# Will this change to a Trainium2 kernel pass its check?

The kernel runs 4 model parts in a row (deberta, fastc, griffin, zamba) on the 8 cores of one Trainium2 chip. It is written with Tile and Bass and kept as a source tree under src/, which a build step joins into one file. The check builds it, runs it in the instruction-level simulator with the race detector on, and compares the outputs with a reference. The source before the change passes.

## The change

~~~diff
--- a/src/deberta/attention.py
+++ b/src/deberta/attention.py
@@ -1,11 +1,14 @@
 from src.common import heads
 from src.common.norm import begin_rows
+from src.deberta import qkv
 from src.deberta.config import H, HALVES, T
-def attend(k, n):
+def attend(k, n, ws):
     pair = lambda name: (k[name + "0"], k[name + "1"])
     bias = k["cols0"][:, 12:18]
     counts = [n]
     def between(h):
+        if h == 2:
+            counts.append(qkv.queries(k, counts[-1], 1, ws, 7))
         if h == 8:
             counts.append(heads.scale(k, counts[-1], 0, H, 0, k["mix"], T))
         if h == 10:
--- a/src/deberta/qkv.py
+++ b/src/deberta/qkv.py
@@ -48,7 +48,7 @@
         nc.vector.tensor_tensor(out=k[f"keys_own{half}"][:], in0=ps, in1=bias, op=ALU.add).then_inc(k.dve, 1)
         done[(k.dve, v + 2 + half)] = [k[f"keys_own{half}"][:]]
     return p + 3, a, v + 3, g
-def queries(k, n, half, ws):
+def queries(k, n, half, ws, bank):
     p, a, v, g = n
     nc, b8 = k.nc, k["stat"][:, 56:62]
     if half == 0:
@@ -56,7 +56,7 @@
         v += 1
         nc.vector.wait_ge(k.dve, v)
     half_ready(k, WQ, half)
-    ps = by_feature(k, ws.view(FIRST + WQ, C, D), half, 0, T, 4 + half)
+    ps = by_feature(k, ws.view(FIRST + WQ, C, D), half, 0, T, bank)
     bias = b8[:, 3 * half : 3 * half + 3].unsqueeze(2).to_broadcast([128, 3, T])
     nc.vector.wait_ge(k.pe, p + 1)
     for odd in range(2):
--- a/src/deberta/sections.py
+++ b/src/deberta/sections.py
@@ -23,9 +23,8 @@
         n = build_consts(k)
         n = qkv.turn_x(k, n)
         n = qkv.keys(k, n, ws, done)
-        n = qkv.queries(k, n, 0, ws)
+        n = qkv.queries(k, n, 0, ws, 4)
         n = qkv.values(k, n, ws, done)
-        n = qkv.queries(k, n, 1, ws)
         close(k, done, n, "ident twice rev ones ones32 half cols0 stat x16 xT qz vrows vrows2 w0 w1 w2 banks0 banks1 banks2 banks3")
     for half in range(2):
         gather(k, k[f"keys{half}"][:], k[f"keys_own{half}"][:], "R p m t -> S p R m t")
@@ -37,7 +36,7 @@
             load.load_bias(k, j)
         for i in range(3, 12):
             ws.load(i, loads[i], done)
-        n = attention.attend(k, (0, 0, 0, 0))
+        n = attention.attend(k, (0, 0, 0, 0), ws)
         n = ffn.project(k, n, ws)
         f_plan.load_behind_deberta(k, ws, done, n)
         load_rows(k, k["vrows2"], g_load.rows(k) + z_load.rows(k), k.got[3])
@@ -46,6 +45,6 @@
         n = ffn.normed(k, n)
         n = f_load.turn_small(k, n)
         n = ffn.ffn(k, n, ws)
-        close(k, done, n, plan.MAIN + " " + f_plan.PREPARED + " ident rev ones half cols0 stat banks0 banks1 banks2 banks3")
+        close(k, done, n, plan.MAIN + " xT " + f_plan.PREPARED + " ident rev ones half cols0 stat banks0 banks1 banks2 banks3")
     return signal(k, [k[name] for name in "pos0 pos1 pos2 pos3 row_bo row_bdown row_gm row_bm".split()])
 
--- a/src/fastc/plan.py
+++ b/src/fastc/plan.py
@@ -51,6 +51,7 @@
     return out
 def load_behind_deberta(k, ws, done, n):
     nc, parts = k.nc, loads(k.ins)
+    nc.sync.wait_ge(k.pe, 1)
     for i in range(3):
         ws.load(FIRST + i, parts[i], done)
     nc.sync.wait_ge(k.pe, n[0])
~~~

## Review

The change moves the half-1 queries from the section of qkv into attend, with PSUM bank 7. This opens src/deberta/attention.py: what does attend call with between(h), and which banks and counts does attend use there?

~~~text
$ cat -n src/deberta/attention.py | sed -n '1,60p'
1	from src.common import heads
2	from src.common.norm import begin_rows
3	from src.deberta.config import H, HALVES, T
4	def attend(k, n):
5	    pair = lambda name: (k[name + "0"], k[name + "1"])
6	    bias = k["cols0"][:, 12:18]
7	    counts = [n]
8	    def between(h):
9	        if h == 8:
10	            counts.append(heads.scale(k, counts[-1], 0, H, 0, k["mix"], T))
11	        if h == 10:
12	            counts.append(heads.turn_back(k, counts[-1], H, 0, k["mix"], k["mixT"], k["rev"], bias, T))
13	    def pos(h):
14	        if h in (3, 6, 9):
15	            k.nc.vector.wait_ge(k.got[4 + h // 3], 48)
16	        return k[f"pos{h // 3}"][0:T, h % 3, :]
17	    heads.attend(k, 0, H, pair("keys"), pair("values"), k["qz"], pair("p"), pair("pt"), pair("s"), pos, T, between)
18	    for i, (lo, w) in enumerate(HALVES):
19	        begin_rows(k, k.bank(i)[0:T, 0:w], k["x16"][0:T, lo : lo + w], k["row_bo"][:, lo : lo + w], k["ident"])
20	    n = heads.scale(k, counts[-1], 0, H, 1, k["mix"], T)
21	    return heads.turn_back(k, n, H, 1, k["mix"], k["mixT"], k["rev"], bias, T)
~~~

This opens src/deberta/qkv.py: which engines, tiles, waits and increments does queries use?

~~~text
$ cat -n src/deberta/qkv.py | sed -n '1,80p'
1	from concourse import mybir
2	from src.deberta.config import C, D, EDGE, FIRST, OWN, T, WK, WQ, WV
3	ALU = mybir.AluOpType
4	VECTORS = 54
5	def turn_x(k, n):
6	    p, a, v, g = n
7	    nc, ps = k.nc, k.bank16(7)[:, 0 : C * T]
8	    nc.tensor.wait_ge(k.pool, g)
9	    nc.tensor.wait_ge(k.got[0], 48)
10	    for c in range(C):
11	        mm = nc.tensor.transpose(ps[:, c * T : c * T + T], k["x16"][0:T, c * 128 : c * 128 + 128], k["ident"][0:T, 0:T])
12	    mm.then_inc(k.pe, 1)
13	    nc.vector.wait_ge(k.pe, p + 1)
14	    nc.vector.tensor_copy(out=k["xT"][:], in_=ps.rearrange("p (c t) -> p c t", t=T)).then_inc(k.dve, 1)
15	    return p + 1, a, v + 1, g
16	def turn_vectors(k, p):
17	    nc, cols = k.nc, k.bank16(6)[:, 0:VECTORS]
18	    nc.tensor.wait_ge(k.got[1], 96)
19	    nc.tensor.transpose(cols, k["vrows"][0:VECTORS, :], k["ident"][0:VECTORS, 0:VECTORS]).then_inc(k.pe, 1)
20	    nc.vector.wait_ge(k.pe, p + 1)
21	    nc.vector.tensor_copy(out=k["cols0"][:, 0:VECTORS], in_=cols).then_inc(k.dve, 1)
22	def by_feature(k, w, half, lo, n, bank):
23	    ps = k.bank(bank)[:, 0 : 3 * n].rearrange("p (m t) -> p m t", t=n)
24	    for m in range(3):
25	        for c in range(C):
26	            f = (3 * half + m) * 128
27	            mm = k.nc.tensor.matmul(ps[:, m, :], lhsT=w[:, c, f : f + 128], rhs=k["xT"][:, c, lo : lo + n], start=c == 0, stop=c == C - 1)
28	    mm.then_inc(k.pe, 1)
29	    return ps
30	def half_ready(k, load, half):
31	    k.nc.tensor.wait_ge(k.got[8 + 2 * load + half], 16)
32	def load(k, ws, load, half, src):
33	    f = slice(384 * half, 384 * half + 384)
34	    dst = ws.view(FIRST + load, C, D)[:, :, f]
35	    k.nc.sync.dma_start(out=dst, in_=src[:, f].rearrange("(c p) n -> p c n", p=128)).then_inc(k.got[8 + 2 * load + half], 16)
36	def keys(k, n, ws, done):
37	    p, a, v, g = n
38	    nc = k.nc
39	    nc.tensor.wait_ge(k.dve, v)
40	    for half in range(2):
41	        half_ready(k, WK, half)
42	        ps = by_feature(k, ws.view(FIRST + WK, C, D), half, EDGE, OWN, half)
43	        if half == 0:
44	            turn_vectors(k, p + 1)
45	            nc.vector.wait_ge(k.dve, v + 1)
46	        bias = k["cols0"][:, 3 * half : 3 * half + 3].unsqueeze(2).to_broadcast([128, 3, OWN])
47	        nc.vector.wait_ge(k.pe, p + 1 + 2 * half)
48	        nc.vector.tensor_tensor(out=k[f"keys_own{half}"][:], in0=ps, in1=bias, op=ALU.add).then_inc(k.dve, 1)
49	        done[(k.dve, v + 2 + half)] = [k[f"keys_own{half}"][:]]
50	    return p + 3, a, v + 3, g
51	def queries(k, n, half, ws):
52	    p, a, v, g = n
53	    nc, b8 = k.nc, k["stat"][:, 56:62]
54	    if half == 0:
55	        nc.vector.tensor_scalar(out=b8, in0=k["cols0"][:, 6:12], scalar1=0.125, scalar2=None, op0=ALU.mult).then_inc(k.dve, 1)
56	        v += 1
57	        nc.vector.wait_ge(k.dve, v)
58	    half_ready(k, WQ, half)
59	    ps = by_feature(k, ws.view(FIRST + WQ, C, D), half, 0, T, 4 + half)
60	    bias = b8[:, 3 * half : 3 * half + 3].unsqueeze(2).to_broadcast([128, 3, T])
61	    nc.vector.wait_ge(k.pe, p + 1)
62	    for odd in range(2):
63	        rows, first = slice(64 * odd, 64 * odd + 64), 6 * half + odd
64	        out = k["qz"][rows, first : first + 5 : 2, :]
65	        nc.vector.scalar_tensor_tensor(out=out, in0=ps[rows, :, ::-1], scalar=0.125, in1=bias[rows], op0=ALU.mult, op1=ALU.add).then_inc(k.dve, 1)
66	    return p + 1, a, v + 2, g
67	def values(k, n, ws, done):
68	    p, a, v, g = n
69	    nc, w = k.nc, ws.view(FIRST + WV, C, D)
70	    for half in range(2):
71	        f, ps = slice(384 * half, 384 * half + 384), k.bank(2 + half)[0:OWN, 0:384]
72	        half_ready(k, WV, half)
73	        for c in range(C):
74	            mm = nc.tensor.matmul(ps, lhsT=k["xT"][:, c, EDGE : EDGE + OWN], rhs=w[:, c, f], start=c == 0, stop=c == C - 1)
75	        mm.then_inc(k.pe, 1)
76	        nc.scalar.wait_ge(k.pe, p + 1 + half)
77	        nc.scalar.copy(out=k[f"values_own{half}"][0:OWN, :], in_=ps).then_inc(k.act, 1)
78	        done[(k.act, a + 1 + half)] = [k[f"values_own{half}"][:]]
79	    return p + 2, a + 2, v, g
~~~

This opens src/deberta/sections.py: how are the two sections opened and closed, and what loads are issued between them?

~~~text
$ cat -n src/deberta/sections.py | sed -n '1,60p'
1	from src.common.consts import build_consts
2	from src.common.exchange import gather, signal
3	from src.common.section import close, section
4	from src.common.vectors import load_rows
5	from src.deberta import attention, ffn, load, plan, qkv
6	from src.fastc import load as f_load
7	from src.fastc import plan as f_plan
8	from src.griffin import load as g_load
9	from src.zamba import load as z_load
10	def run(k, ws):
11	    nc, loads = k.nc, plan.loads(k.ins)
12	    with section(k, "d_keys") as done:
13	        w = [k.ins["deberta_w_" + name] for name in "kqv"]
14	        qkv.load(k, ws, 0, 0, w[0])
15	        k.pid_act, k.pid_sp = nc.scalar.partition_id(), nc.sync.partition_id()
16	        load.load_rows(k, done)
17	        nc.sync.wait_ge(k.got[0], 48)
18	        for i, half in ((0, 1), (1, 0), (2, 0), (2, 1), (1, 1)):
19	            qkv.load(k, ws, i, half, w[i])
20	        load.load_bias(k, 0)
21	        done[(k.got[4], 48)] = [k["pos0"][:]]
22	        f_load.load_small(k, done)
23	        n = build_consts(k)
24	        n = qkv.turn_x(k, n)
25	        n = qkv.keys(k, n, ws, done)
26	        n = qkv.queries(k, n, 0, ws)
27	        n = qkv.values(k, n, ws, done)
28	        n = qkv.queries(k, n, 1, ws)
29	        close(k, done, n, "ident twice rev ones ones32 half cols0 stat x16 xT qz vrows vrows2 w0 w1 w2 banks0 banks1 banks2 banks3")
30	    for half in range(2):
31	        gather(k, k[f"keys{half}"][:], k[f"keys_own{half}"][:], "R p m t -> S p R m t")
32	    for half in range(2):
33	        gather(k, k[f"values{half}"][:], k[f"values_own{half}"][0:96, :], "R (c i) f -> S (R i) c f", c=6)
34	    with section(k, "d_main") as done:
35	        nc.sync.wait_ge(k.scored, 1)
36	        for j in range(1, 4):
37	            load.load_bias(k, j)
38	        for i in range(3, 12):
39	            ws.load(i, loads[i], done)
40	        n = attention.attend(k, (0, 0, 0, 0))
41	        n = ffn.project(k, n, ws)
42	        f_plan.load_behind_deberta(k, ws, done, n)
43	        load_rows(k, k["vrows2"], g_load.rows(k) + z_load.rows(k), k.got[3])
44	        z_load.load_small(k, k.got[3])
45	        done[(k.got[3], 16 * 27)] = [k[name][:] for name in ("vrows2", "z_wdt", "z_heads")]
46	        n = ffn.normed(k, n)
47	        n = f_load.turn_small(k, n)
48	        n = ffn.ffn(k, n, ws)
49	        close(k, done, n, plan.MAIN + " " + f_plan.PREPARED + " ident rev ones half cols0 stat banks0 banks1 banks2 banks3")
50	    return signal(k, [k[name] for name in "pos0 pos1 pos2 pos3 row_bo row_bdown row_gm row_bm".split()])
~~~

The change adds a wait for k.pe to reach 1 in load_behind_deberta. This opens src/fastc/plan.py: which weight loads are behind it?

~~~text
$ cat -n src/fastc/plan.py | sed -n '1,80p'
1	from src.common.arena import BF, F32, GB, LAST, WORK
2	from src.fastc.config import BLOCKS, C, D, FF, FIRST, OWN, ROWS, T, TAPS
3	def place(k):
4	    k.place_all(LAST + 2560, [("rope", (128, 4, T), F32), ("rot", (128, 128), BF), ("fropein", (128, 2, 32), BF), ("frope4", (128, 2, 4, 32), BF)])
5	    k.place("f_rows", (128, 2, D), BF, LAST + 5248)
6	    k.place_all(GB, [*[(f"f_keys{i}", (128, 8, C // 2, OWN), BF) for i in range(2)], *[(f"f_values{i}", (128, BLOCKS, D // 2), BF) for i in range(2)], ("f_diag", (128, TAPS * C, 128), BF)])
7	    k.place("y1", (128, D), BF, LAST + 5248)
8	    end = k.place_all(WORK, OWN_TENSORS)
9	    assert end <= LAST, end - WORK
10	OWN_TENSORS = [
11	    ("fx", (128, D), BF),
12	    ("ftmp", (128, D), F32),
13	    ("fnorm", (128, D), BF),
14	    ("fhT", (128, C, T), BF),
15	    ("fhid", (128, FF // 128, T), BF),
16	    ("fraw", (128, 2, C, T), BF),
17	    ("ft1", (128, C, T), F32),
18	    ("ft2", (128, C, T), F32),
19	    ("f_qz", (128, 2 * C, T), BF),
20	    ("f_keys_own", (128, C, OWN), BF),
21	    ("f_values_own", (128, D), BF),
22	    ("fu", (128, C, T), BF),
23	    ("fu2", (128, C, T), BF),
24	    ("fsig", (128, C, T), F32),
25	    ("fmix", (128, D), BF),
26	    ("fmixT", (128, C, T), BF),
27	    ("wide_g", (128, D), F32),
28	    ("wide_b", (128, D), F32),
29	    ("f_p0", (128, 768), BF),
30	    ("f_p1", (128, 768), BF),
31	    ("f_pt0", (128, BLOCKS, T), BF),
32	    ("f_pt1", (128, BLOCKS, T), BF),
33	]
34	PREPARED = "vrows1 fropein frope4 cols1 rope rot"
35	FIRST_PART = "y0 fx fnorm fhT fhid fraw ft1 ft2 f_qz f_diag f_rows cols1 rope rot"
36	ATTENTION = "fx f_qz fmix fmixT wide_g wide_b f_p0 f_p1 f_pt0 f_pt1 f_keys0 f_keys1 f_values0 f_values1 f_rows cols1"
37	REST = "fx ftmp fnorm fhT fhid fu fu2 fsig wide_g wide_b y1 f_diag f_rows edge cols1"
38	def row(k, name):
39	    i = ROWS.index(name)
40	    at = 32 * (i % 3)
41	    return k["f_rows"][at : at + 1, i // 3, :]
42	def loads(ins):
43	    w = lambda n: ins["fastc_w_" + n]
44	    n = C * D
45	    out = [[("", 0, 1024, w("f1up")[:, 1024 * j : 1024 * j + 1024])] for j in range(2)]
46	    out += [[("", 0, D, w("f1down")[1024 * j : 1024 * j + 1024, :])] for j in range(2)]
47	    out += [[("", 0, D, w("q")[:, :]), ("", n, D, w("k")[:, :])], [("", 0, D, w("v")[:, :]), ("", n, D, w("o")[:, :])]]
48	    out += [[("", 0, 1024, w("pw1")[:, :])], [("", 0, D, w("pw2")[:, :])]]
49	    out += [[("", 0, 1024, w("f2up")[:, 1024 * j : 1024 * j + 1024])] for j in range(2)]
50	    out += [[("", 0, D, w("f2down")[1024 * j : 1024 * j + 1024, :])] for j in range(2)]
51	    return out
52	def load_behind_deberta(k, ws, done, n):
53	    nc, parts = k.nc, loads(k.ins)
54	    for i in range(3):
55	        ws.load(FIRST + i, parts[i], done)
56	    nc.sync.wait_ge(k.pe, n[0])
57	    ws.load(FIRST + 3, parts[3], done, 16)
58	    for j in range(2):
59	        nc.sync.wait_ge(k.upped, 6 * j + 6)
60	        ws.load(FIRST + 4 + j, parts[4 + j], done, 16)
61	def load_rest(k, ws, done):
62	    for i, part in enumerate(loads(k.ins)[6:]):
63	        ws.load(FIRST + 6 + i, part, done)
~~~

The lines showed attend calling heads.attend with qz and a between hook, and queries for half 1 incrementing k.pe once and k.dve twice. Hazards: bank 7 sharing, qz read before its write, the FIRST+WQ slot, k.pe counts, cleared got semaphores. Which banks, waits and hook positions does heads.attend have?

~~~text
$ cat -n src/common/heads.py | sed -n '1,80p'
1	from concourse import mybir
2	ALU = mybir.AluOpType
3	ACT = mybir.ActivationFunctionType
4	E = 64
5	N = 96
6	B = 6
7	def attend(k, q, heads, keys, values, qz, p, pt, neg, pos, T, between):
8	    nc, st = k.nc, k["stat"]
9	    per = heads // 2
10	    psum = lambda h: k.ps[h % 2][0:T, :].rearrange("p (r x) -> p r x", x=128)[:, :, 0:N]
11	    turned = lambda h: k.bank16(4 + h % 2)[:, 0 : B * T].rearrange("p (c t) -> p c t", t=T)
12	    def score(h):
13	        m, mine = h // 2, keys[h // per]
14	        for half in range(2):
15	            r = slice(4 * half, 4 * half + 4)
16	            mm = nc.tensor.matmul(psum(h)[:, r, :], lhsT=qz[:, h, :], rhs=mine[:, r, m % (per // 2), :], start=True, stop=True)
17	        mm.then_inc(k.scored, 1)
18	    def maximum(h):
19	        top = st[0:T, h : h + 1]
20	        nc.vector.wait_ge(k.scored, q + h + 1)
21	        if pos is None:
22	            op = nc.vector.tensor_reduce(out=top, in_=psum(h), axis=mybir.AxisListType.XY, op=ALU.max, negate=True)
23	        else:
24	            by_core = lambda ap: ap.rearrange("p (r x) -> p r x", x=N)
25	            op = nc.vector.tensor_tensor_reduce(
26	                out=by_core(neg[h % 2][0:T, :]), in0=psum(h), in1=by_core(pos(h)), scale=-1.0, scalar=3e38, op0=ALU.add, op1=ALU.min, accum_out=top
27	            )
28	        op.then_inc(k.topped, 1)
29	    def exponential(h):
30	        blocks = lambda ap: ap.rearrange("p r (c i) -> p r c i", i=16)
31	        src = psum(h) if pos is None else neg[h % 2][0:T, :].rearrange("p (r x) -> p r x", x=N)
32	        out = p[h % 2][0:T, :].rearrange("p (c r i) -> p r c i", c=B, r=8)
33	        nc.scalar.wait_ge(k.topped, q + h + 1)
34	        nc.scalar.activation(
35	            out=out, in_=blocks(src), func=ACT.Exp, bias=st[0:T, h : h + 1], scale=1.0 if pos is None else -1.0, accum_out=st[0:T, 16 + h : 17 + h]
36	        ).then_inc(k.exped, 1)
37	    def turn(h):
38	        nc.tensor.wait_ge(k.exped, q + h + 1)
39	        for c in range(B):
40	            mm = nc.tensor.transpose(turned(h)[:, c, :], p[h % 2][0:T, c * 128 : c * 128 + 128], k["ident"][0:T, 0:T])
41	        mm.then_inc(k.turned, 1)
42	    def mix(h):
43	        out = k.bank(6 + h // per)[0:T, (h % per) * E : (h % per) * E + E]
44	        nc.tensor.wait_ge((k.copied0, k.copied1)[h % 2], q // 2 + h // 2 + 1)
45	        for c in range(B):
46	            mm = nc.tensor.matmul(out, lhsT=pt[h % 2][:, c, :], rhs=values[h // per][:, c, h % per * E : h % per * E + E], start=c == 0, stop=c == B - 1)
47	        mm.then_inc(k.mixed, 1)
48	    nc.scalar.preload_act_table(ACT.Exp)
49	    score(0)
50	    score(1)
51	    maximum(0)
52	    maximum(1)
53	    exponential(0)
54	    for h in range(heads):
55	        turn(h)
56	        if h + 2 < heads:
57	            score(h + 2)
58	        if h:
59	            mix(h - 1)
60	        if h % 2 == 0:
61	            nc.vector.wait_ge(k.turned, q + h + 1)
62	            nc.vector.tensor_copy(out=pt[0][:], in_=turned(h)).then_inc(k.copied0, 1)
63	        if h + 2 < heads:
64	            maximum(h + 2)
65	        if h + 1 < heads:
66	            exponential(h + 1)
67	        if h % 2:
68	            nc.scalar.wait_ge(k.turned, q + h + 1)
69	            nc.scalar.copy(out=pt[1][:], in_=turned(h)).then_inc(k.copied1, 1)
70	        between(h)
71	    mix(heads - 1)
72	def scale(k, n, q, heads, i, mix, T):
73	    p, a, v, g = n
74	    nc, st, per = k.nc, k["stat"], heads // 2
75	    by_head = lambda ap: ap.rearrange("p (h e) -> p h e", e=E)
76	    at = per * i
77	    nc.vector.wait_ge(k.exped, q + at + per)
78	    nc.vector.reciprocal(out=st[0:T, 40 + at : 40 + at + per], in_=st[0:T, 16 + at : 16 + at + per]).then_inc(k.dve, 1)
79	    nc.vector.wait_ge(k.mixed, q + at + per)
80	    nc.vector.wait_ge(k.dve, v + 1)
~~~

The lines showed the d_keys close list naming qz, xT, stat and four banks tiles, and a d_main section after it. Hazard: semaphores cleared or tiles released between sections. What do section and close reset, wait for, and release in src/common/section.py?

~~~text
$ cat -n src/common/section.py | sed -n '1,80p'
1	from contextlib import contextmanager
2	@contextmanager
3	def section(k, name):
4	    done = {}
5	    with k.tc.tile_critical(name=name, done=done):
6	        yield done
7	def close(k, done, n, names):
8	    tensors = [k[name] for name in names.split()]
9	    for sem, count in zip((k.pe, k.act, k.dve, k.pool), n):
10	        if count:
11	            done.setdefault((sem, count), []).extend(t[:] for t in tensors)
~~~

The lines showed ws.view used with FIRST+WQ and ws.load used in d_main and load_behind_deberta, while their definition was not printed. Hazard: the WQ slot is overwritten while the moved matmuls read it. Where are FIRST, WQ, the ws class and the got semaphores defined?

~~~text
$ grep -rnE 'class |FIRST =|FIRST, |W[KQV] ?=|WK, WQ|\bgot\b|def view|def load\(' src
src/griffin/gates.py:22:    def view(x, tile):
src/griffin/config.py:11:FIRST = 24
src/griffin/plan.py:2:from src.griffin.config import A, B, CH, FF, FIRST, GU, KC, M, N, PART, TAPS, UD
src/deberta/config.py:10:FIRST = 0
src/deberta/config.py:11:WK, WQ, WV, WO, UP, DOWN = 0, 1, 2, 3, 4, 8
src/deberta/sections.py:17:        nc.sync.wait_ge(k.got[0], 48)
src/deberta/sections.py:21:        done[(k.got[4], 48)] = [k["pos0"][:]]
src/deberta/sections.py:43:        load_rows(k, k["vrows2"], g_load.rows(k) + z_load.rows(k), k.got[3])
src/deberta/sections.py:44:        z_load.load_small(k, k.got[3])
src/deberta/sections.py:45:        done[(k.got[3], 16 * 27)] = [k[name][:] for name in ("vrows2", "z_wdt", "z_heads")]
src/deberta/attention.py:15:            k.nc.vector.wait_ge(k.got[4 + h // 3], 48)
src/deberta/ffn.py:4:from src.deberta.config import C, D, DOWN, EPS, FF, FIRST, HALVES, T, UP, WO
src/deberta/load.py:11:        nc.scalar.dma_start(out=k["x16"][row : row + n, :], in_=x[bass.ds(first, n), :]).then_inc(k.got[0], 16)
src/deberta/load.py:14:        nc.scalar.dma_start(out=k["vrows"][at : at + src.shape[0], :], in_=src).then_inc(k.got[1], 16)
src/deberta/load.py:16:        nc.scalar.dma_start(out=k[name][:], in_=k.ins["deberta_" + src].rearrange("(o f) -> o f", o=1)).then_inc(k.got[3], 16)
src/deberta/load.py:17:    done[(k.got[3], 16 * len(ROWS))] = [k[name][:] for name, _ in ROWS]
src/deberta/load.py:23:        nc.sync.dma_start(out=k[f"pos{j}"][T - row - n : T - row, :, :], in_=src).then_inc(k.got[4 + j], 16)
src/deberta/qkv.py:2:from src.deberta.config import C, D, EDGE, FIRST, OWN, T, WK, WQ, WV
src/deberta/qkv.py:9:    nc.tensor.wait_ge(k.got[0], 48)
src/deberta/qkv.py:18:    nc.tensor.wait_ge(k.got[1], 96)
src/deberta/qkv.py:31:    k.nc.tensor.wait_ge(k.got[8 + 2 * load + half], 16)
src/deberta/qkv.py:32:def load(k, ws, load, half, src):
src/deberta/qkv.py:35:    k.nc.sync.dma_start(out=dst, in_=src[:, f].rearrange("(c p) n -> p c n", p=128)).then_inc(k.got[8 + 2 * load + half], 16)
src/common/arena.py:14:class Kit:
src/common/arena.py:24:        self.got = [tc.alloc_semaphore(f"got{i}") for i in range(14)]
src/common/stream.py:2:class Stream:
src/common/stream.py:7:    def view(self, i, chunks, width):
src/common/stream.py:9:    def load(self, i, parts, done, before=0):
src/build.py:43:class Module:
src/build.py:112:            self.edit(n.lineno, line.index(n.name.encode(), line.index(b"class " if isinstance(n, ast.ClassDef) else b"def ", n.col_offset) + 4), n.name, self.prefix + n.name)
src/build.py:158:def load(name):
src/fastc/config.py:11:FIRST = 12
src/fastc/plan.py:2:from src.fastc.config import BLOCKS, C, D, FF, FIRST, OWN, ROWS, T, TAPS
src/fastc/conv.py:3:from src.fastc.config import C, COLS, D, EDGE, EPS, FIRST, OWN, PW1, PW2, T, TAPS
src/fastc/attention.py:3:from src.fastc.config import C, COLS, D, FIRST, H, T, VO
src/fastc/ffn.py:3:from src.fastc.config import C, COLS, D, EPS, FF, FIRST, T
src/fastc/load.py:12:    load = lambda out, src: nc.sync.dma_start(out=out, in_=src).then_inc(k.got[2], 16)
src/fastc/load.py:26:    done[(k.got[2], SMALL)] = [k[name][:] for name in ("vrows1", "f_rows", "edge", "fropein")]
src/fastc/qkv.py:2:from src.fastc.config import C, COLS, D, EDGE, FIRST, OWN, QK, T, VO
src/zamba/config.py:10:FIRST = 28
(43 lines in all)
~~~

Scoring head 6 follows turn(4), whose wait of exped 5 leads to maximum(4), emitted ahead of the moved vector writes at between(2). Waits in queries hit got[8 + 2*WQ + half], so index 11 with WQ equal to 1, incremented in section d_keys; between sections, semaphores may restart. What do the docs say on tile_critical, done, semaphore clears and race rules?

~~~text
$ grep -rnE 'tile_critical|[Rr]ace detector|done=|cleared|zeroed' docs
(library or docs, not printed)
~~~

The listing of got showed src/common/stream.py as the home of class Stream with view and load. Hazard: loads refill the w1 slot, which the moved matmuls read. Which slot does load index 13 take, and which semaphores does Stream.load use?

~~~text
$ cat -n src/common/stream.py | sed -n '1,40p'
1	from src.common.arena import BF, RING, SLOT, SLOTS
2	class Stream:
3	    def __init__(self, k):
4	        self.k = k
5	        self.sem = [k.tc.alloc_semaphore(f"weights{i}") for i in range(SLOTS)]
6	        self.slots = [k.place(f"w{i}", (128, SLOT // 2), BF, RING + SLOT * i) for i in range(SLOTS)]
7	    def view(self, i, chunks, width):
8	        return self.slots[i % SLOTS][:, 0 : chunks * width].rearrange("p (c n) -> p c n", n=width)
9	    def load(self, i, parts, done, before=0):
10	        nc, sem, slot, count = self.k.nc, self.sem[i % SLOTS], self.slots[i % SLOTS], before
11	        for kind, at, pitch, src in parts:
12	            if kind == "b":
13	                pieces = [(slot[:, at : at + src.shape[2]], src)]
14	            else:
15	                src = src.rearrange("c p n -> p c n") if kind == "a" else src.rearrange("(c p) n -> p c n", p=128)
16	                start = at // pitch * pitch
17	                dst = slot[:, start : start + src.shape[1] * pitch].rearrange("p (c n) -> p c n", n=pitch)
18	                pieces = [(dst[:, :, at - start : at - start + src.shape[2]], src)]
19	            for out, piece in pieces:
20	                nc.sync.dma_start(out=out, in_=piece).then_inc(sem, 16)
21	                count += 16
22	        done.pop((sem, before), None)
23	        done[(sem, count)] = [slot[:]]
24	        return count
~~~

The got listing showed FIRST as 0 and WQ as 1 in src/deberta/config.py, while H, T and D were not printed. Which values do H, C, D, T and OWN have, so that head indices and offsets can be set?

~~~text
$ cat -n src/deberta/config.py | sed -n '1,30p'
1	D = 768
2	H = 12
3	E = 64
4	OWN = 96
5	EDGE = 4
6	T = OWN + 2 * EDGE
7	C = D // 128
8	FF = 3072
9	EPS = 1e-5
10	FIRST = 0
11	WK, WQ, WV, WO, UP, DOWN = 0, 1, 2, 3, 4, 8
12	HALVES = ((0, 512), (512, 256))
~~~

The docs grep pointed to docs/trainium-docs/programming-models/02-tile.md, lines 118 to 161, on critical sections; Stream.load maps index 13 to slot 1 and uses weights semaphores, never got in those lines; H is 12. Are the waits of a body counted from the entry of the section?

~~~text
$ cat -n docs/trainium-docs/programming-models/02-tile.md | sed -n '114,168p'
(library or docs, not printed)
~~~

The docs say listed semaphores count from section entry and Tile leaves the order among a body's own instructions to the kernel. The function begin_rows is called after heads.attend and before the last scale, and its own increments were not printed. Does begin_rows in src/common/norm.py increment k.pe?

~~~text
$ cat -n src/common/norm.py | sed -n '1,40p'
1	from concourse import mybir
2	ALU = mybir.AluOpType
3	ACT = mybir.ActivationFunctionType
4	def one_row(k, row, T):
5	    at = row.base_partition()
6	    return k["ones"][at : at + 1, 0:T]
7	def begin_rows(k, out, res, row, eye):
8	    T = out.shape[0]
9	    k.nc.tensor.matmul(out, lhsT=eye[0:T, 0:T], rhs=res, start=True, stop=False)
10	    k.nc.tensor.matmul(out, lhsT=one_row(k, row, T), rhs=row, start=False, stop=False)
11	def begin_turned(k, out, xT, row):
12	    T = out.shape[0]
13	    k.nc.tensor.matmul(out, lhsT=one_row(k, row, T), rhs=row, start=True, stop=False)
14	    for c in range(xT.shape[1]):
15	        k.nc.tensor.matmul(out[:, c * 128 : c * 128 + 128], lhsT=xT[:, c, :], rhs=k["ident"][:], start=False, stop=False)
16	def stats(k, n, parts, first):
17	    p, a, v, g = n
18	    for i, x in enumerate(parts):
19	        k.nc.vector.wait_ge(k.pe, first + i)
20	        k.nc.vector.bn_stats(out=k["stat"][0 : x.shape[0], 6 * i : 6 * i + 6], in_=x).then_inc(k.dve, 1)
21	    return p, a, v + len(parts), g
22	def deviation(k, n, parts, rows, eps):
23	    p, a, v, g = n
24	    nc, s = k.nc, k["stat"]
25	    nc.vector.wait_ge(k.dve, v)
26	    nc.vector.bn_aggr(out=s[0:rows, 12:14], in_=s[0:rows, 0 : 6 * parts]).then_inc(k.dve, 1)
27	    nc.vector.wait_ge(k.dve, v + 1)
28	    nc.vector.tensor_scalar(out=s[0:rows, 14:15], in0=s[0:rows, 13:14], scalar1=eps, scalar2=None, op0=ALU.add).then_inc(k.dve, 1)
29	    nc.gpsimd.wait_ge(k.dve, v + 2)
30	    nc.gpsimd.tensor_tensor(out=s[0:rows, 15:16], in0=s[0:rows, 14:15], in1=k["half"][0:rows, 0:1], op=ALU.pow).then_inc(k.pool, 1)
31	    return p, a, v + 2, g + 1
32	def center(k, n, norm, x, rows, width):
33	    p, a, v, g = n
34	    nc, s, half = k.nc, k["stat"], width // 256
35	    nc.vector.wait_ge(k.pool, g)
36	    for i in range(2):
37	        f = slice(128 * half * i, 128 * half * (i + 1))
38	        nc.vector.tensor_scalar(out=norm[:, f], in0=x(f), scalar1=s[0:rows, 12:13], scalar2=s[0:rows, 15:16], op0=ALU.subtract, op1=ALU.mult).then_inc(k.dve, 1)
39	        nc.tensor.wait_ge(k.dve, v + i + 1)
40	        for c in range(half):
~~~

The printed lines show begin_rows without an increment. What remains is whether the check reports the unordered pair on qz between the moved vector writes and score(6).

## Verdict

1. The change moves the half-1 queries from d_keys to between(2) in d_main, on bank 7; they write qz heads 6 to 11. Before, the d_keys close listed qz, so Tile ordered the reads of d_main; it does not order the instructions of one body among themselves.
2. Bank 7: mix(6) waits for copied0 at 4, incremented by the vector copy of h=6, behind the moved reads. Closed.
3. Slot w1: index 13 is slot 1; the new sync wait needs k.pe 1, whose first increment in d_main is in the moved queries, at between(2). Closed.
4. The got[11] wait: printed done lines list got 2, 3 and 4, not 11, so 16 likely stays absolute. d_keys no longer waits for that DMA; the moved wait does. Likely closed.
5. Deciding risk: score(6) is emitted at h=4 after turn(4), which waits for exped 5. exponential(4) waits for topped 5, from maximum(4), emitted at h=2 ahead of the moved writes. mix(2) needs copied0 2, also ahead. maximum(5), behind the writes, gates turn(5), after score(6). The tensor engine's qz[:,6,:] read is unordered with the vector write of rows 0:64, head 6. This likely fires as a data race.

Forecast: data race.

## The check

~~~text
tile_stack_deberta_fastc_griffin_zamba.py: 46 modules, 1971 lines
E   concourse.bass_interp.WorkerRaceCondition: Worker process crashed during simulation: 1 (exit code 1), 2 (exit code 1), 3 (exit code 1), 4 (exit code 1), 5 (exit code 1), 6 (exit code 1), 7 (exit code 1), 8 (exit code 1)
E   Worker 1 raised bass_rust.RaceCondition: Single-core race (core 0)
E   READ(timed_kernel/qz_139) without proper synchronization with prior op WRITE(timed_kernel/qz_139) which is DVE instruction #27, but this READ is only synchronized with DVE instructions through #26.
E   Prior Instruction I-598 : DVE TensorScalarPtr wait:S[count_pe]>=8 out=[dt.bfloat16@timed_kernel/qz_139_set+624:[[1248, 64], [208, 3], [1, 104]]] in=[dt.float32@banks3_set+615:[[1024, 64], [104, 3], [-1, 104]], 0.125, dt.float32@timed_kernel/stat_128_set+59:[[64, 64], [1, 3], [0, 104]]] op0=AluOpType.mult reverse0=False op1=AluOpType.add reverse1=False apply_transpose=False is_tensor_scalar_addr=False is_scalar_tensor_tensor=True is_tensor_tensor_scan=False negate_second_output=False  update:S[count_dve]++1 layer=timed_kernel
E   Current Instruction I-629 :  PE Matmult wait:S[DMAHOSTGEN2_88]>=16 out=[dt.float32@banks0_set:[[1024, 104], [128, 4], [1, 96]]] in=[dt.bfloat16@timed_kernel/keys1_117_set:[[2304, 128], [288, 4], [1, 96]], dt.bfloat16@timed_kernel/qz_139_set+624:[[1248, 128], [1, 104]]] start_tensor_calc=True stop_tensor_calc=True tile_size=(128, 128) tile_position=(0, 0)  layer=timed_kernel
E   Prior WRITE AP: PhysicalAccessPattern(ap=[[1248, 64], [208, 3], [1, 104]], offset=624, dtype=dt.bfloat16, dynamic_ap_info=None, memref='timed_kernel/qz_139', memsetref='timed_kernel/qz_139_set', shape_register=None, bass_ap=None)
E   Current READ AP: PhysicalAccessPattern(ap=[[1248, 128], [1, 104]], offset=624, dtype=dt.bfloat16, dynamic_ap_info=None, memref='timed_kernel/qz_139', memsetref='timed_kernel/qz_139_set', shape_register=None, bass_ap=None)
E   Shadow view of prior WRITE:356
E   Shadow view of current READ:368
E   Prior Instruction Traceback:
E     File "test_sim_stack_deberta_fastc_griffin_zamba.py", line 1161, in test_tile_stack_deberta_fastc_griffin_zamba
E       _rtest()
E     File "test_sim_stack_deberta_fastc_griffin_zamba.py", line 867, in test_tile_stack_deberta_fastc_griffin_zamba
E       _ret = tile_stack_deberta_fastc_griffin_zamba_kernel(tc, ins, outs)
E     File "src/main.py:11, in tile_stack_deberta_fastc_griffin_zamba_kernel
E       schedule__run(tc, ins, outs, stack)
E     File "src/schedule.py:27, in schedule__run
E       fastc_sections__run(k, ws, deberta_sections__run(k, ws))
E     File "src/deberta/sections.py:39, in deberta_sections__run
E       n = deberta_attention__attend(k, (0, 0, 0, 0), ws)
E     File "src/deberta/attention.py:20, in deberta_attention__attend
E       common_heads__attend(k, 0, deberta_config__H, pair("keys"), pair("values"), k["qz"], pair("p"), pair("pt"), pair("s"), pos, deberta_config__T, between)
E     File "src/common/heads.py:70, in common_heads__attend
E       between(h)
E     File "src/deberta/attention.py:11, in between
E       counts.append(deberta_qkv__queries(k, counts[-1], 1, ws, 7))
E     File "src/deberta/qkv.py:65, in deberta_qkv__queries
E       nc.vector.scalar_tensor_tensor(out=out, in0=ps[rows, :, ::-1], scalar=0.125, in1=bias[rows], op0=deberta_qkv__ALU.mult, op1=deberta_qkv__ALU.add).then_inc(k.dve, 1)
E   Current Instruction Traceback:
E     File "test_sim_stack_deberta_fastc_griffin_zamba.py", line 1161, in test_tile_stack_deberta_fastc_griffin_zamba
E       _rtest()
E     File "test_sim_stack_deberta_fastc_griffin_zamba.py", line 867, in test_tile_stack_deberta_fastc_griffin_zamba
E       _ret = tile_stack_deberta_fastc_griffin_zamba_kernel(tc, ins, outs)
E     File "src/main.py:11, in tile_stack_deberta_fastc_griffin_zamba_kernel
E       schedule__run(tc, ins, outs, stack)
E     File "src/schedule.py:27, in schedule__run
E       fastc_sections__run(k, ws, deberta_sections__run(k, ws))
E     File "src/deberta/sections.py:39, in deberta_sections__run
E       n = deberta_attention__attend(k, (0, 0, 0, 0), ws)
E     File "src/deberta/attention.py:20, in deberta_attention__attend
...
E     File "src/common/heads.py:16, in score
E       mm = nc.tensor.matmul(psum(h)[:, r, :], lhsT=qz[:, h, :], rhs=mine[:, r, m % (per // 2), :], start=True, stop=True)
E   caused by RuntimeError: in instruction I-629: OpDebugInfo(OpDebugInfoData { op_name: None, tensorizer_id: None, filename: Some("tile_stack_deberta_fastc_griffin_zamba.py"), lineno: Some(323), bass_funcname: Some("common_heads__attend.<locals>.score"), kernel_name: Some("test_tile_stack_deberta_fastc_griffin_zamba:timed_kernel"), 
E   (The other workers' errors are in this exception's `raised`, and on stderr.)
1 failed
~~~

## Finding the cause

The run answered the question on qz: the check reports a single-core race between the vector write from src/deberta/qkv.py line 65 and the read of score, offset 624, which is head 6 with T of 104. What remains is whether a tensor wait on k.dve at between(3) cures it.

The message names a WRITE of qz by DVE instruction I-598, from qkv.py line 65, and a READ by PE Matmult I-629, from score in heads.py line 16. Both start at element 624, which is head 6 (6 times T, 104). The new between(2) branch in attention.py moves the write into d_main, the same body as the read, and Tile does not order the instructions of one body among themselves. score(6) is emitted at h=4 behind turn(4), which waits for exped 5. exponential(4) waits for topped 5, which maximum(4) adds ahead of the moved writes, and mix(2) needs copied0 2, also ahead. Nothing ahead of score(6) makes the tensor engine wait for the two k.dve increments of the moved queries. A wait for the k.dve count at between(3) stands ahead of turn(4) and score(6).

~~~diff
--- a/src/deberta/attention.py
+++ b/src/deberta/attention.py
@@ -9,6 +9,8 @@
     def between(h):
         if h == 2:
             counts.append(qkv.queries(k, counts[-1], 1, ws, 7))
+        if h == 3:
+            k.nc.tensor.wait_ge(k.dve, counts[-1][2])
         if h == 8:
             counts.append(heads.scale(k, counts[-1], 0, H, 0, k["mix"], T))
         if h == 10:
~~~

The check likely passes. The tensor engine waits for k.dve 2 after mix(2) and before turn(4), so the qz reads from score(6) on follow both writes. The writes need score(4), turn(2) and the moved matmuls, all earlier on the tensor engine, so no cycle of waits is expected.

~~~text
tile_stack_deberta_fastc_griffin_zamba.py: 46 modules, 1973 lines
Relative error of output 0 in the simulator: 3.781e-03
Relative error of output 1 in the simulator: 5.708e-03
Relative error of output 2 in the simulator: 8.386e-03
Relative error of output 3 in the simulator: 9.517e-03
1 passed
~~~

## Why

The change moves the half-1 call of queries (src/deberta/qkv.py) from d_keys into between(2) in d_main, where it writes into heads 6 to 11 of qz. The matmul of score(6) in src/common/heads.py reads head 6 behind turn(4), whose wait on exped leads through exponential(4) to maximum(4), ahead of the moved writes on the vector engine. By 02-tile.md, the order among instructions of one tile_critical body is left to the kernel. The changed kernel failed with a RaceCondition between the write of qkv.py line 65 and score's read. Adding just a tensor-engine wait at between(3) for the k.dve count after queries let the check pass.

In these runs, these qz writes and the score reads passed in separate sections, with qz listed at the first one's close, or in one section with that wait, and raced there without it.

Read before the verdict: src/deberta/attention.py:1-60, src/deberta/qkv.py:1-80, src/deberta/sections.py:1-60, src/fastc/plan.py:1-80, src/common/heads.py:1-80, src/common/section.py:1-80, src/common/stream.py:1-40, src/deberta/config.py:1-30, docs/trainium-docs/programming-models/02-tile.md:114-168, src/common/norm.py:1-40.
